# Will this change to a Trainium2 kernel pass its check?

The kernel runs 3 model parts in a row (swinl, fnetl, tinyllama) on the 8 cores of one Trainium2 chip. It is written with Tile and Bass and kept as a source tree under src/, which a build step joins into one file. The check builds it, runs it in the instruction-level simulator with the race detector on, and compares the outputs with a reference. The source before the change passes.

## The change

~~~diff
--- a/src/common/exchange.py
+++ b/src/common/exchange.py
@@ -29,4 +29,6 @@
         self._send(name, out, mine, None, rearrange="R (S p) n -> S (R p) n")
     def slices(self, name, mine):
         self._send(name, self.kn[name][:], mine, None, rearrange="R p S f -> S p R f")
+    def columns(self, name, mine):
+        self._send(name, self.kn[name][:], mine, None, repeat="R p j f -> S p j R f")
 
--- a/src/common/newton.py
+++ b/src/common/newton.py
@@ -11,4 +11,11 @@
         nc.vector.scalar_tensor_tensor(t, y, x, y, ALU.mult, ALU.mult)
         nc.vector.tensor_scalar(t, t, -0.5, 1.5, ALU.mult, ALU.add)
         nc.vector.tensor_tensor(y, y, t, ALU.mult)
+def wide(nc, y, x, t):
+    guess(nc, y, x)
+    for _ in range(3):
+        nc.vector.tensor_tensor(t, y, y, ALU.mult)
+        nc.vector.tensor_tensor(t, t, x, ALU.mult)
+        nc.vector.tensor_scalar(t, t, -0.5, 1.5, ALU.mult, ALU.add)
+        nc.vector.tensor_tensor(y, y, t, ALU.mult)
 
--- a/src/common/stream.py
+++ b/src/common/stream.py
@@ -6,13 +6,14 @@
         self.sems = [kn.tc.alloc_semaphore(f"stream{i}") for i in range(RING)]
         self.scratch = kn.nc.dram_tensor("stream_gate", [16, 2], mybir.dt.bfloat16)
         self.gates = 0
-    def issue(self, loads):
+    def issue(self, loads, queue=None):
+        queue = queue or self.kn.nc.sync
         for tile, parts, *more in loads:
             sem = self.sems[self.count % RING]
             self.count += 1
             with self.kn.tc.tile_critical(done={(sem, 16 * len(parts)): [tile[:], *more]}):
                 for out, src in parts:
-                    self.kn.nc.sync.dma_start(out=out, in_=src).then_inc(sem, 16)
+                    queue.dma_start(out=out, in_=src).then_inc(sem, 16)
     def gate(self, tile):
         self.kn.nc.sync.dma_start(out=self.scratch[self.gates : self.gates + 1, :], in_=tile[0:1, 0:2])
         self.gates += 1
--- a/src/common/vectors.py
+++ b/src/common/vectors.py
@@ -29,6 +29,6 @@
     evac.copy(nc, "v", cols[:, :n], ps[:])
     return views(kn, cols, names)
 def runs(kn, loaded, cols, names):
-    kn.nc.gpsimd.tensor_copy(cols[:], loaded[:])
+    kn.nc.vector.tensor_copy(cols[:], loaded[:])
     return views(kn, cols, names)
 
--- a/src/fnetl/norms.py
+++ b/src/fnetl/norms.py
@@ -1,6 +1,7 @@
+from src.common import newton
 from src.common.kinds import ACT, ALU, F32, P
 from src.common.norm import rsqrt
-from src.fnetl.config import CH, KT, LAST
+from src.fnetl.config import CH, EPS, KT, LAST
 WIDTH = {"last": CH, "rest": LAST}
 def center(kn, part, bank, square):
     nc, w, v = kn.nc, WIDTH[part], kn["v_" + part]
@@ -21,4 +22,20 @@
     r = kn.new("r_" + part)
     rsqrt(nc, r[:], ps[:], kn["eps6"][:])
     nc.vector.tensor_tensor(kn.new("n_" + part)[:], kn["c_" + part][:], r[:].unsqueeze(1).broadcast_to([P, KT, w]), ALU.mult)
+def scale_rest(kn, banks):
+    nc, part, r, diag = kn.nc, "rest", kn.new("r_rest"), kn.new("r_diag")
+    chunks = LAST // CH
+    ps = kn.psum("var_ps", [CH, chunks], F32, banks[0])
+    for c in range(chunks):
+        for k in range(KT):
+            nc.tensor.matmul(ps[:, c : c + 1], kn["sq_rest"][:, k, c * CH : (c + 1) * CH], kn["mean_w"][:, 0:1], start=k == 0, stop=k == KT - 1)
+    x, y, t = (r[:, i * chunks : (i + 1) * chunks] for i in range(3))
+    nc.vector.tensor_scalar(x, ps[:], EPS, None, ALU.add)
+    newton.wide(nc, y, x, t)
+    for c in range(chunks):
+        nc.vector.tensor_scalar(diag[:, c, :], kn["ident"][:CH, :CH], y[:, c : c + 1], None, ALU.mult)
+    wide = kn.psum("scale_ps", [P, LAST], F32, banks[1])
+    for c in range(chunks):
+        nc.tensor.matmul(wide[:, c * CH : (c + 1) * CH], kn["ones_f32"][:], diag[:, c, :], start=True, stop=True)
+    nc.vector.tensor_tensor(kn.new("n_" + part)[:], kn["c_" + part][:], wide[:].unsqueeze(1).broadcast_to([P, KT, LAST]), ALU.mult)
 
--- a/src/fnetl/out.py
+++ b/src/fnetl/out.py
@@ -3,10 +3,9 @@
     for j in range(4):
         src = kn["quad_rest"][32 * j : 32 * j + SH].rearrange("p c f -> p (c f)")
         kn.ex.gather(f"quad_all{j}", src)
-def y1_rest(kn):
+def y1_rest(kn, queues):
     for j in range(4):
         for c in range(3):
             dst = kn.outs[1][c * CH : (c + 1) * CH, j * QUAD : (j + 1) * QUAD].rearrange("(r p) f -> p r f", p=SH)
-            queue = kn.nc.sync if (j + c) % 2 == 0 else kn.nc.scalar
-            queue.dma_start(out=dst, in_=kn[f"quad_all{j}"][:, :, c * QUAD : (c + 1) * QUAD])
+            queues[(j + c) % len(queues)].dma_start(out=dst, in_=kn[f"quad_all{j}"][:, :, c * QUAD : (c + 1) * QUAD])
 
--- a/src/fnetl/plan.py
+++ b/src/fnetl/plan.py
@@ -8,15 +8,15 @@
     "f_up": ([P, KT, FF], BF16, "start", "t_down"),
     "f_down": ([P, FT, D], BF16, "start", "t_down"),
     "f_run": ([P, FT], BF16, "start", "f_dft"),
-    "f_runs": ([P, FT], F32, "f_dft", "f_norm"),
+    "f_runs": ([P, FT], F32, "s_proj", "f_norm"),
     "f_rows": ([16, P], BF16, "start", "f_dft"),
-    "f_cols": ([P, 16], F32, "f_dft", "f_norm"),
-    "f_bcol": ([P, KT], BF16, "f_dft", "f_dft"),
-    "f_bias": ([P, FT], F32, "f_dft", "t_down"),
-    "diag": ([P, KT, P], BF16, "f_dft", "t_down"),
-    "mean_w": ([P, P], BF16, "s_mlp", "t_mid"),
-    "sel": ([98, 32], BF16, "s_mlp", "end"),
-    "quad_mean": ([P, P], F32, "s_mlp", "end"),
+    "f_cols": ([P, 16], F32, "s_proj", "f_norm"),
+    "f_bcol": ([P, KT], BF16, "s_proj", "f_dft"),
+    "f_bias": ([P, FT], F32, "s_proj", "t_down"),
+    "diag": ([P, KT, P], BF16, "s_proj", "t_down"),
+    "mean_w": ([P, P], BF16, "start", "t_up"),
+    "sel": ([98, 32], BF16, "start", "end"),
+    "quad_mean": ([P, P], F32, "start", "end"),
     "quad_g": ([P, 2, QUAD], BF16, "start", "end"),
     "g_last": ([P, 2, CH], BF16, "f_dft", "f_dft"),
     "xT_last": ([P, CH], BF16, "f_dft", "f_dft"),
@@ -33,9 +33,11 @@
     "sq_last": ([P, KT, CH], BF16, "f_norm", "f_norm"),
     "sq_rest": ([P, KT, LAST], BF16, "f_sum", "t_up"),
     "r_last": ([P, CH], F32, "f_norm", "f_norm"),
-    "r_rest": ([P, LAST], F32, "f_sum", "t_up"),
+    "r_rest": ([CH, 9], F32, "t_up", "t_up"),
+    "r_diag": ([CH, 3, CH], F32, "t_up", "t_up"),
+    "ones_f32": ([CH, P], F32, "start", "t_up"),
     "n_last": ([P, KT, CH], BF16, "f_norm", "f_mlp"),
-    "n_rest": ([P, KT, LAST], BF16, "f_sum", "t_down"),
+    "n_rest": ([P, KT, LAST], BF16, "t_up", "t_down"),
     "hid_last": ([P, FT, CH], BF16, "f_mlp", "f_mlp"),
     "hid_rest": ([P, FT, LAST], BF16, "t_mid", "t_down"),
     "quad_rest": ([P, 3, QUAD], BF16, "t_rest", "end"),
@@ -48,6 +50,6 @@
     PLAN[f"q_mv{_i}"] = ([P, 8], F32, "f_sum" if _last else "t_rest", "f_sum" if _last else "t_rest")
     PLAN[f"q_n{_i}"] = ([P, QUAD], F32, "f_sum" if _last else "t_rest", "f_sum" if _last else "t_rest")
     PLAN[f"quad_all{_i}"] = ([SH, CORES, 3 * QUAD], BF16, "t_rest", "end")
-PLAN["sel_wide"] = ([CH, CORES, SH], F32, "s_mlp", "s_mlp")
-PLAN["quad_wide"] = ([P, 7, P], F32, "s_mlp", "s_mlp")
+PLAN["sel_wide"] = ([CH, CORES, SH], F32, "start", "s_attn")
+PLAN["quad_wide"] = ([P, 7, P], F32, "start", "s_attn")
 
--- a/src/fnetl/prep.py
+++ b/src/fnetl/prep.py
@@ -4,6 +4,7 @@
 def constants(kn):
     nc = kn.nc
     nc.vector.memset(kn.new("mean_w")[:], 1.0 / D)
+    nc.vector.memset(kn.new("ones_f32")[:], 1.0)
     sel, wide = kn.new("sel"), kn.new("sel_wide")
     nc.vector.memset(sel[:], 0.0)
     nc.gpsimd.memset(wide[:], 1.0)
--- a/src/schedule.py
+++ b/src/schedule.py
@@ -15,9 +15,10 @@
 from src.tinyllama import plan as t_plan
 PHASES = (
     ["spread0", "spread1", "spread2", "late_all"],
-    ["early_all", "late_got0", "late_got1", "late_got2", "g_all_last", "v_last", "g_all_rest", *(f"early_got{r}" for r in range(4)), "got3", "zT", "v_rest"],
-    ["x_rows", "hid_all0", "hid_all1", "early_got4", "got0", "got1", "got2", "y2"],
-    ["y0_rows", *(f"quad_all{j}" for j in range(4))],
+    ["early_all", "late_got0", "late_got1", "late_got2", "g_all_last", "v_last", "g_all_rest"]
+    + ["early_got0", "early_got1", "got3", "v_rest", "early_got2", "zT", "early_got3", "early_got4"],
+    ["hid_all0", "hid_all1", "y0_rows", "x_rows", "got0", "got1", "y2", "got2"],
+    [f"quad_all{j}" for j in range(4)],
 )
 PLAN = {**consts.PLAN, **warm.PLAN, **s_plan.PLAN, **f_plan.PLAN, **t_plan.PLAN}
 def run(tc, ins, outs):
@@ -35,45 +36,49 @@
     warm.make(kn)
     warm.spin(kn, 10, 7)
     ex.open(PHASES[0])
-    s_load.late_small(kn)
     stream.issue(s_load.weights(kn, ("w_k", "w_q")))
     swinl.begin(kn)
-    warm.spin(kn, 8, 7)
-    stream.issue(s_load.bias(kn, 0))
+    warm.spin(kn, 6, 7)
     stream.issue(s_load.weights(kn, ("w_v",)))
     stream.issue(s_load.bias(kn, 1))
     stream.issue(s_load.bias(kn, 2))
     stream.issue(s_load.spread_tokens(kn))
     stream.issue(s_load.weights(kn, ("w_o", "w_up", "w_down")))
+    s_load.late_small(kn)
     spread.perm(kn)
     spread.slides(kn)
     spread.sel16(kn)
     f_load.small(kn)
     t_load.small(kn)
+    prep.constants(kn)
     stream.issue(f_load.weights(kn))
-    stream.issue(t_load.gate_up(kn))
-    stream.issue(t_load.down(kn))
+    gate_up_loads = t_load.gate_up(kn)
+    stream.issue(gate_up_loads[:4])
     swinl.attention(kn)
+    stream.gate(kn["late_all"][:, 0, :])
+    stream.issue(gate_up_loads[4:6])
+    ex.open(PHASES[1])
     proj.early(kn)
     tables.use(kn, tables.GELU)
-    ex.open(PHASES[1])
+    proj.send_early(kn)
     f_load.bias_rows(kn, (3,))
-    proj.send_early(kn)
-    prep.constants(kn)
-    warm.spin(kn, 16, 5)
+    prep.columns(kn)
+    t_load.columns(kn)
+    warm.spin(kn, 10, 5)
+    prep.fold(kn, 6)
+    dft.negate_sin(kn)
     swinl.late(kn)
-    swinl.early_up(kn, (0, 3))
-    swinl.late_sum(kn)
-    dft.negate_sin(kn)
+    fold.unit(kn, 0, 0, "gsgs")
+    swinl.late_sum(kn, [lambda: swinl.early_up(kn, (0, 3), (0,)), lambda: swinl.early_up(kn, (0, 3), (1,))])
     dft.tokens(kn, "last", (1, 2, 3))
+    fold.unit(kn, 1, 0, "gsgs")
+    swinl.early_up(kn, (0, 3), (2,))
     swinl.early_up(kn, (3, 5))
     tables.use(kn, tables.LN_EXP)
-    prep.columns(kn)
-    t_load.columns(kn)
-    fold.unit(kn, 0, 0, "gsgs")
     dft.features(kn, "last", 4)
-    prep.fold(kn, 5)
-    fold.unit(kn, 1, 0, "gsgs")
+    stream.gate(kn["v_last"][:, 0, :])
+    stream.issue(gate_up_loads[6:])
+    stream.issue(t_load.down(kn))
     dft.tokens(kn, "rest", (1, 2, 3), behind="v_last")
     norms.center(kn, "last", 0, "s")
     swinl.early_down(kn, 0, (6, 7))
@@ -86,48 +91,51 @@
     tables.use(kn, tables.LN_EXP)
     fold.unit(kn, 0, 1, "gsgs")
     dft.features(kn, "rest", 1)
-    swinl.early_down(kn, 2, (2, 3))
     ps = sums.total(kn, 3, 0)
     sums.norm(kn, 3, ps, 7, kn.new("z_own")[:], tables=True)
+    swinl.early_down(kn, 2, (2, 3))
     handover.send(kn, 7)
+    tables.use(kn, tables.SILU)
     fold.unit(kn, 1, 1, "gsgs")
     swinl.early_down(kn, 3, (5, 6))
+    swinl.early_down(kn, 4, (3, 4))
+    ex.open(PHASES[2])
     gate_up.begin(kn)
     gate_up.in_order(kn)
     norms.center(kn, "rest", 7, "v")
     ps0 = gate_up.matmuls(kn, 0)
     gate_up.mean_square(kn)
-    ex.open(PHASES[2])
-    norms.scale(kn, "rest", 5)
-    tables.use(kn, tables.SILU)
     gate_up.hidden(kn, 0, ps0)
-    s_sums.send_rows_late(kn)
     ps1 = gate_up.matmuls(kn, 1)
     gate_up.turn_and_send(kn, 0)
     gate_up.hidden(kn, 1, ps1)
     gate_up.turn_and_send(kn, 1)
     tables.use(kn, tables.GELU)
+    norms.scale_rest(kn, (0, 1))
+    s_sums.early(kn, (2, 3), "vs")
+    s_sums.send_rows_early(kn)
+    s_sums.send_rows_late(kn)
     f_load.bias_rows(kn, (0, 1, 2))
-    swinl.early_down(kn, 4, (0, 1))
-    f_mlp.up(kn, "rest", (2, 3))
-    for ch in range(3):
-        f_mlp.down(kn, "rest", ch, kn.new(f"part{ch}"), ((0, 1), (2, 3), (4, 5))[ch], "vs")
-        sums.send(kn, ch)
+    f_mlp.up(kn, "rest", (4, 5))
+    f_mlp.down(kn, "rest", 0, kn.new("part0"), (0, 1), "vs")
+    sums.send(kn, 0)
     y2 = down.begin(kn)
     down.half(kn, y2, 0)
+    f_mlp.down(kn, "rest", 1, kn.new("part1"), (2, 3), "vs")
+    sums.send(kn, 1)
     down.half(kn, y2, 1)
     down.finish(kn, y2)
+    f_mlp.down(kn, "rest", 2, kn.new("part2"), (4, 5), "vs")
+    sums.send(kn, 2)
+    s_sums.rows_early(kn, kn.nc.sync)
+    s_sums.rows_late(kn, kn.nc.scalar)
+    handover.y1_rows(kn, 0, "s")
     ex.open(PHASES[3])
     kn.new("quad_rest")
     for ch in range(3):
         ps = sums.total(kn, ch, 1 + ch)
         sums.norm(kn, ch, ps, 4, kn["quad_rest"][:, ch, :])
     out.send_rest(kn)
-    s_sums.early(kn, (5, 6), "vs")
-    s_sums.send_rows_early(kn)
-    handover.y1_rows(kn, 0, "s")
-    s_sums.rows_late(kn)
-    out.y1_rest(kn)
-    s_sums.rows_early(kn)
+    out.y1_rest(kn, (kn.nc.sync, kn.nc.scalar))
     ex.close()
 
--- a/src/swinl/layer.py
+++ b/src/swinl/layer.py
@@ -1,12 +1,13 @@
 from src.common import vectors, warm
 from src.common.kinds import F32, P
-from src.swinl import mlp, norms, order, proj, qkv, sums
+from src.swinl import load, mlp, norms, order, proj, qkv, sums
 from src.swinl.attention import Attention
 from src.swinl.config import BLOCKS, BLOCKS2, FT, LATE, RUNS, RUNS2
 def begin(kn):
     cols = vectors.runs(kn, kn["s_run"], kn.new("s_runs"), RUNS)
     norms.first_stats(kn)
     norms.first_turn(kn, cols)
+    kn.stream.issue(load.bias(kn, 0), kn.nc.scalar)
     kn.s_cols = vectors.blocks(kn, kn["s_rows"], kn.new("s_cols"), BLOCKS, 7)
     qkv.begin(kn)
 def attention(kn):
@@ -27,13 +28,15 @@
         out = kn.new(f"late_part{r}")
         mlp.down(kn, "late", r, out, ((5, 0), (1, 2), (3, 4))[r], "vs")
         mlp.send_late(kn, r, out)
-def late_sum(kn):
+def late_sum(kn, between):
     ps = kn.psum("x_ps", [P, LATE, P], F32, 5)
     kn.new("x")
     for r in range(LATE):
         sums.late(kn, r, ps, "v")
-def early_up(kn, tiles):
-    for m in range(FT):
+        if r < len(between):
+            between[r]()
+def early_up(kn, tiles, ms=range(FT)):
+    for m in ms:
         mlp.up(kn, "early", tiles, m, (6, 7, 0)[m])
 def early_down(kn, r, banks):
     out = kn.new(f"early_part{r}")
--- a/src/swinl/load.py
+++ b/src/swinl/load.py
@@ -16,13 +16,13 @@
     return [(x, [(x[r * SH : (r + 1) * SH, :], kn.ins["swinl_x"][bass.ds(kn.pid * SH + r * P, SH), :]) for r in range(CORES)])]
 def small(kn):
     q = kn.nc.scalar
-    vectors.load_runs(kn, q, kn.new("s_run"), RUNS)
     first = BIAS_ZERO - (P - 1) - kn.half * OWN
     table = kn.new("table")
     for a in range(3):
         for i in range(2):
             src = bass.AP(kn.ins["swinl_pos_bias"], first + (8 * a + 4 * i) * BIAS_ROW, [[BIAS_ROW, 4], [1, BIAS_SPAN]])
             q.dma_start(out=table[4 * a : 4 * a + 4, i, :], in_=src)
+    vectors.load_runs(kn, q, kn.new("s_run"), RUNS)
     vectors.load_blocks(kn, q, kn.new("s_rows"), BLOCKS)
 def late_small(kn):
     q = kn.nc.gpsimd
--- a/src/swinl/plan.py
+++ b/src/swinl/plan.py
@@ -13,20 +13,20 @@
     "pb1": ([P, UNITS // 3, WINDOW, 2], BF16, "start", "s_attn"),
     "pb2": ([P, UNITS // 3, WINDOW, 2], BF16, "start", "s_attn"),
     "w_up": ([P, KT, FF], BF16, "start", "f_mlp"),
-    "w_down": ([P, FT, D], BF16, "start", "t_mid"),
+    "w_down": ([P, FT, D], BF16, "start", "t_up"),
     "perm": ([P, P], BF16, "start", "s_proj"),
-    "perm_early": ([P, 96], BF16, "start", "t_rest"),
-    "slide": ([P, SLIDE], BF16, "start", "s_norm"),
+    "perm_early": ([P, 96], BF16, "start", "t_up"),
+    "slide": ([P, SLIDE], BF16, "start", "s_attn"),
     "own_slide": ([P, P], BF16, "start", "t_up"),
     "table": ([UNITS, 2, BIAS_SPAN], BF16, "start", "s_attn"),
     "pairs": ([UNITS, BIAS_SPAN, 2], BF16, "start", "s_attn"),
     "b_down": ([P, D], BF16, "start", "s_proj"),
-    "sel16": ([P, 2, 32], BF16, "start", "t_rest"),
-    "sel16_wide": ([P, CORES, SH], F32, "start", "s_norm"),
+    "sel16": ([P, 2, 32], BF16, "start", "t_up"),
+    "sel16_wide": ([P, CORES, SH], F32, "start", "s_attn"),
     "s_rows": ([12, P], BF16, "start", "s_attn"),
     "s_rows2": ([6, P], BF16, "start", "s_attn"),
     "s_run": ([P, 12], BF16, "start", "s_norm"),
-    "s_run2": ([P, 15], BF16, "start", "s_norm"),
+    "s_run2": ([P, 15], BF16, "start", "s_attn"),
     "s_cols": ([P, 12], F32, "start", "s_attn"),
     "s_cols2": ([P, 6], F32, "start", "s_attn"),
     "s_runs": ([P, 12], F32, "start", "s_norm"),
@@ -39,20 +39,20 @@
     "kT": ([P, KT, WINDOW], BF16, "s_attn", "s_attn"),
     "v": ([P, 2, HEADS, DIM + 1], BF16, "s_attn", "s_attn"),
     "mixT": ([P, KT, P], BF16, "s_attn", "s_proj"),
-    "x1b": ([P, D], BF16, "s_proj", "t_rest"),
+    "x1b": ([P, D], BF16, "s_proj", "t_up"),
     "h2": ([P, D], BF16, "s_proj", "s_proj"),
     "h2_late": ([P, KT, LATE * SH], BF16, "s_proj", "s_mlp"),
     "h2_early": ([P, KT, EARLY * SH], BF16, "s_proj", "f_dft"),
     "late_all": ([P, CORES, KT * LATE * SH], BF16, "start", "s_mlp"),
     "early_all": ([P, CORES, KT * EARLY * SH], BF16, "s_proj", "f_mlp"),
     "hid_late": ([P, FT, LATE * P], BF16, "s_mlp", "s_mlp"),
-    "hid_early": ([P, FT, EARLY * P], BF16, "s_mlp", "t_mid"),
+    "hid_early": ([P, FT, EARLY * P], BF16, "s_mlp", "t_up"),
     "x": ([P, LATE, P], BF16, "s_mlp", "end"),
     "bn": ([P, 3, 2, 6], F32, "s_norm", "s_proj"),
     "mv": ([P, 3, 4], F32, "s_norm", "s_proj"),
-    "x_rows": ([P, CORES, LATE * P], BF16, "t_up", "end"),
-    "y0_rows": ([EARLY * SH, CORES, D], BF16, "t_rest", "end"),
-    "y0_early": ([EARLY * SH, D], BF16, "t_rest", "end"),
+    "x_rows": ([P, LATE, CORES, P], BF16, "t_up", "end"),
+    "y0_rows": ([EARLY * SH, CORES, D], BF16, "t_up", "end"),
+    "y0_early": ([EARLY * SH, D], BF16, "t_up", "end"),
 }
 for _i in range(E_RING):
     PLAN[f"e{_i}"] = ([P, 2, WINDOW], BF16, "s_attn", "s_attn")
@@ -66,6 +66,6 @@
     PLAN[f"late_part{_i}"] = ([P, WIDE], BF16, "s_mlp", "f_dft")
     PLAN[f"late_got{_i}"] = ([P, CORES, P], BF16, "s_proj", "s_mlp")
 for _i in range(EARLY):
-    PLAN[f"early_part{_i}"] = ([P, D], BF16, "f_norm", "t_mid")
-    PLAN[f"early_got{_i}"] = ([P, D], BF16, "s_proj" if _i < 4 else "t_up", "t_rest")
+    PLAN[f"early_part{_i}"] = ([P, D], BF16, "s_mlp", "t_up")
+    PLAN[f"early_got{_i}"] = ([P, D], BF16, "s_proj", "t_up")
 
--- a/src/swinl/sums.py
+++ b/src/swinl/sums.py
@@ -17,15 +17,14 @@
         evac.copy(nc, engines[n], out[:, a:b], ps[: EARLY * SH, :])
 def send_rows_early(kn):
     kn.ex.gather("y0_rows", kn["y0_early"][:])
-def rows_early(kn):
+def rows_early(kn, queue):
     dst = kn.outs[0][: EARLY * P, :].rearrange("(r s i) f -> r i s f", r=EARLY, i=SH)
     for r in range(EARLY):
-        kn.nc.sync.dma_start(out=dst[r], in_=kn["y0_rows"][SH * r : SH * (r + 1)])
+        queue.dma_start(out=dst[r], in_=kn["y0_rows"][SH * r : SH * (r + 1)])
 def send_rows_late(kn):
-    kn.ex.gather("x_rows", kn["x"][:].rearrange("p r f -> p (r f)"))
-def rows_late(kn):
+    kn.ex.columns("x_rows", kn["x"][:])
+def rows_late(kn, queue):
     for r in range(LATE):
         first = (EARLY + r) * P
-        dst = kn.outs[0][first : first + P, :].rearrange("p (c f) -> p c f", f=P)
-        kn.nc.sync.dma_start(out=dst, in_=kn["x_rows"][:, : D // P, r * P : (r + 1) * P])
+        queue.dma_start(out=kn.outs[0][first : first + P, :], in_=kn["x_rows"][:, r, : D // P, :].rearrange("p c f -> p (c f)"))
 
--- a/src/tinyllama/plan.py
+++ b/src/tinyllama/plan.py
@@ -2,7 +2,7 @@
 from src.tinyllama.config import CHUNK, HALF, KT, OUT, SH, TOK, ZK
 PLAN = {
     "t_rows": ([KT, P], BF16, "start", "f_dft"),
-    "t_cols": ([P, KT], F32, "f_dft", "t_up"),
+    "t_cols": ([P, KT], F32, "s_proj", "t_up"),
     "t_mean": ([P, 1], BF16, "start", "t_up"),
     "zT_own": ([P, ZK, SH], BF16, "f_sum", "f_sum"),
     "z_own": ([P, 256], BF16, "f_sum", "f_sum"),
~~~

## Review

The diff rewrites the order of calls in src/schedule.py, moves ex.open(PHASES[1]), and shifts many lifetimes in the three plan.py files. Which calls stand in the unchanged lines of run, and at which points do stages begin, so that the new lifetimes can be set against the calls that touch the tiles?

~~~text
$ cat -n src/schedule.py | sed -n '1,80p'
1	from contextlib import ExitStack
2	from src.common import consts, tables, warm
3	from src.common.context import Kernel
4	from src.fnetl import dft, norms, out, prep, sums
5	from src.fnetl import load as f_load
6	from src.fnetl import mlp as f_mlp
7	from src.fnetl import plan as f_plan
8	from src.swinl import layer as swinl
9	from src.swinl import proj, spread
10	from src.swinl import load as s_load
11	from src.swinl import plan as s_plan
12	from src.swinl import sums as s_sums
13	from src.tinyllama import down, fold, gate_up, handover
14	from src.tinyllama import load as t_load
15	from src.tinyllama import plan as t_plan
16	PHASES = (
17	    ["spread0", "spread1", "spread2", "late_all"],
18	    ["early_all", "late_got0", "late_got1", "late_got2", "g_all_last", "v_last", "g_all_rest", *(f"early_got{r}" for r in range(4)), "got3", "zT", "v_rest"],
19	    ["x_rows", "hid_all0", "hid_all1", "early_got4", "got0", "got1", "got2", "y2"],
20	    ["y0_rows", *(f"quad_all{j}" for j in range(4))],
21	)
22	PLAN = {**consts.PLAN, **warm.PLAN, **s_plan.PLAN, **f_plan.PLAN, **t_plan.PLAN}
23	def run(tc, ins, outs):
24	    with ExitStack() as stack:
25	        kn = Kernel(tc, ins, outs, stack, PLAN)
26	        stack.enter_context(tc.manual_schedule())
27	        stages(kn)
28	def stages(kn):
29	    stream, ex = kn.stream, kn.ex
30	    tables.use(kn, tables.LN_EXP)
31	    stream.issue(s_load.tokens(kn))
32	    s_load.small(kn)
33	    consts.make(kn)
34	    s_load.bias_table(kn)
35	    warm.make(kn)
36	    warm.spin(kn, 10, 7)
37	    ex.open(PHASES[0])
38	    s_load.late_small(kn)
39	    stream.issue(s_load.weights(kn, ("w_k", "w_q")))
40	    swinl.begin(kn)
41	    warm.spin(kn, 8, 7)
42	    stream.issue(s_load.bias(kn, 0))
43	    stream.issue(s_load.weights(kn, ("w_v",)))
44	    stream.issue(s_load.bias(kn, 1))
45	    stream.issue(s_load.bias(kn, 2))
46	    stream.issue(s_load.spread_tokens(kn))
47	    stream.issue(s_load.weights(kn, ("w_o", "w_up", "w_down")))
48	    spread.perm(kn)
49	    spread.slides(kn)
50	    spread.sel16(kn)
51	    f_load.small(kn)
52	    t_load.small(kn)
53	    stream.issue(f_load.weights(kn))
54	    stream.issue(t_load.gate_up(kn))
55	    stream.issue(t_load.down(kn))
56	    swinl.attention(kn)
57	    proj.early(kn)
58	    tables.use(kn, tables.GELU)
59	    ex.open(PHASES[1])
60	    f_load.bias_rows(kn, (3,))
61	    proj.send_early(kn)
62	    prep.constants(kn)
63	    warm.spin(kn, 16, 5)
64	    swinl.late(kn)
65	    swinl.early_up(kn, (0, 3))
66	    swinl.late_sum(kn)
67	    dft.negate_sin(kn)
68	    dft.tokens(kn, "last", (1, 2, 3))
69	    swinl.early_up(kn, (3, 5))
70	    tables.use(kn, tables.LN_EXP)
71	    prep.columns(kn)
72	    t_load.columns(kn)
73	    fold.unit(kn, 0, 0, "gsgs")
74	    dft.features(kn, "last", 4)
75	    prep.fold(kn, 5)
76	    fold.unit(kn, 1, 0, "gsgs")
77	    dft.tokens(kn, "rest", (1, 2, 3), behind="v_last")
78	    norms.center(kn, "last", 0, "s")
79	    swinl.early_down(kn, 0, (6, 7))
80	    norms.scale(kn, "last", 5)
~~~

The old run passes one PLAN to Kernel; lines 31-80 show the order of calls but no marker of a stage. The plan hunks change the begin and end names of many tiles. Which file places tiles from these names?

~~~text
$ grep -rnE 'arena|Arena|STAGES|stages import|def (open|new|psum|gather|columns|slices|_send|close|gate|spread)|def (constants|columns|fold|wide|mean_square|in_order|turn_and_send|y1_rows|send|total|begin)\(' src
src/swinl/proj.py:6:def begin(kn):
src/swinl/layer.py:6:def begin(kn):
src/swinl/load.py:14:def spread_tokens(kn):
src/swinl/qkv.py:5:def begin(kn):
src/common/stages.py:1:STAGES = (
src/common/stages.py:6:    return STAGES.index(stage)
src/common/arena.py:3:from src.common.stages import index
src/common/arena.py:29:class Arena:
src/common/arena.py:33:        self.sbuf = stack.enter_context(tc.tile_pool(name="arena", bufs=1))
src/common/arena.py:40:    def psum(self, name, shape, dtype, bank):
src/common/stream.py:16:    def gate(self, tile):
src/common/exchange.py:7:    def open(self, names):
src/common/exchange.py:16:    def close(self):
src/common/exchange.py:20:    def _send(self, name, out, mine, behind, **pattern):
src/common/exchange.py:25:    def gather(self, name, mine, behind=None):
src/common/exchange.py:30:    def slices(self, name, mine):
src/common/context.py:1:from src.common.arena import Arena
src/common/context.py:7:        self.arena = Arena(tc, stack, plan)
src/common/context.py:11:    def new(self, name):
src/common/context.py:12:        self.t[name] = self.arena[name]
src/common/context.py:16:    def psum(self, name, shape, dtype, bank):
src/common/context.py:17:        return self.arena.psum(name, shape, dtype, bank)
src/tinyllama/down.py:6:def begin(kn):
src/tinyllama/handover.py:4:def send(kn, bank):
src/tinyllama/handover.py:14:def y1_rows(kn, bank, eng):
src/tinyllama/load.py:9:def columns(kn):
src/tinyllama/load.py:11:def gate_up(kn):
src/tinyllama/gate_up.py:6:def in_order(kn):
src/tinyllama/gate_up.py:12:def mean_square(kn):
src/tinyllama/gate_up.py:32:def turn_and_send(kn, n):
src/tinyllama/gate_up.py:40:def begin(kn):
src/build.py:3:The modules import each other as usual, by full path: "from src.common.arena import place", "from src.common import arena".
src/fnetl/sums.py:4:def send(kn, i):
src/fnetl/sums.py:6:def total(kn, i, bank):
src/fnetl/prep.py:4:def constants(kn):
src/fnetl/prep.py:19:def columns(kn):
src/fnetl/prep.py:27:def fold(kn, bank):
~~~

That grep showed src/common/arena.py importing index from src/common/stages.py, and Kernel holding an Arena built from the plan. The lifetimes in the plan hunks decide what shares bytes there. How does place assign bytes, and what happens when it runs out?

~~~text
$ cat -n src/common/arena.py | sed -n '1,60p'
1	import concourse.bass as bass
2	from concourse import mybir
3	from src.common.stages import index
4	SBUF_BYTES = 208 * 1024 - 512
5	BANK_BYTES = 2048
6	ALIGN = 64
7	def nbytes(shape, dtype):
8	    n = mybir.dt.size(dtype)
9	    for d in shape[1:]:
10	        n *= d
11	    return -(-n // ALIGN) * ALIGN
12	def place(plan):
13	    todo = sorted(plan, key=lambda n: (index(plan[n][2]), -nbytes(*plan[n][:2])))
14	    done, where, top = [], {}, 0
15	    for name in todo:
16	        shape, dtype, first, last = plan[name]
17	        size, a, b = nbytes(shape, dtype), index(first), index(last)
18	        taken = sorted((o, o + s) for o, s, x, y in done if x <= b and a <= y)
19	        at = 0
20	        for lo, hi in taken:
21	            if at + size <= lo:
22	                break
23	            at = max(at, hi)
24	        done.append((at, size, a, b))
25	        where[name] = at
26	        top = max(top, at + size)
27	    assert top <= SBUF_BYTES, f"the plan needs {top} bytes per partition, {SBUF_BYTES} are there"
28	    return where, top
29	class Arena:
30	    def __init__(self, tc, stack, plan):
31	        self.plan = plan
32	        self.where, self.top = place(plan)
33	        self.sbuf = stack.enter_context(tc.tile_pool(name="arena", bufs=1))
34	        self.banks = stack.enter_context(tc.tile_pool(name="banks", bufs=1, space=bass.MemoryType.PSUM))
35	        self.count = 0
36	    def __getitem__(self, name):
37	        shape, dtype, _, _ = self.plan[name]
38	        self.count += 1
39	        return self.sbuf.tile(shape, dtype, name=f"{name}_{self.count}", offset=self.where[name])
40	    def psum(self, name, shape, dtype, bank):
41	        assert 0 <= bank < 8
42	        self.count += 1
43	        return self.banks.tile(shape, dtype, name=f"{name}_{self.count}", offset=bank * BANK_BYTES)
~~~

Lines 12-28 give the first gap at 64-byte steps among tiles whose stage ranges meet, and assert the total against 212480 bytes. Stage names are compared through index in src/common/stages.py. In what order do the stages run there, which decides every changed range in the plan hunks?

~~~text
$ cat -n src/common/stages.py | sed -n '1,10p'
1	STAGES = (
2	    "start", "s_norm", "s_attn", "s_proj", "s_mlp",
3	    "f_dft", "f_norm", "f_mlp", "f_sum", "t_up", "t_mid", "t_down", "t_rest", "end",
4	)
5	def index(stage):
6	    return STAGES.index(stage)
~~~

The order is start, s_norm, s_attn, s_proj, s_mlp, f_dft, f_norm, f_mlp, f_sum, t_up, t_mid, t_down, t_rest, end. prep.constants moves before swinl.attention and prep.columns before swinl.late, and the plan hunks move their tiles. Which tiles, engines and PSUM banks do constants, columns and fold in src/fnetl/prep.py allocate, read and write?

~~~text
$ cat -n src/fnetl/prep.py | sed -n '1,50p'
1	from src.common import vectors
2	from src.common.kinds import ALU, CORES, F32, P, X
3	from src.fnetl.config import BLOCKS, CH, D, FT, KT, RUNS, SH
4	def constants(kn):
5	    nc = kn.nc
6	    nc.vector.memset(kn.new("mean_w")[:], 1.0 / D)
7	    sel, wide = kn.new("sel"), kn.new("sel_wide")
8	    nc.vector.memset(sel[:], 0.0)
9	    nc.gpsimd.memset(wide[:], 1.0)
10	    nc.gpsimd.affine_select(wide[:], wide[:], [[-SH, CORES], [-1, SH]], ALU.is_equal, 0.0, base=0, channel_multiplier=1)
11	    with nc.allow_low_precision("0 or 1"):
12	        nc.vector.tensor_reduce(sel[:CH, :SH], wide[:].rearrange("p r t -> p t r"), X, ALU.add)
13	    nc.vector.memset(sel[96:98, :SH], 1.0)
14	    quad, q4 = kn.new("quad_mean"), kn.new("quad_wide")
15	    nc.gpsimd.memset(q4[:], 0.25)
16	    for d in range(7):
17	        nc.gpsimd.affine_select(q4[:, d, :], q4[:, d, :], [[-1, P]], ALU.is_equal, 0.0, base=32 * (d - 3), channel_multiplier=1)
18	    nc.vector.tensor_reduce(quad[:], q4[:].rearrange("p d j -> p j d"), X, ALU.add)
19	def columns(kn):
20	    nc = kn.nc
21	    kn.f_cols = vectors.blocks(kn, kn["f_rows"], kn.new("f_cols"), BLOCKS, 7)
22	    kn.f_runs = vectors.runs(kn, kn["f_run"], kn.new("f_runs"), RUNS)
23	    nc.vector.tensor_copy(kn.new("f_bcol")[:], kn.f_cols["fnetl_b_a0"])
24	    diag = kn.new("diag")
25	    for k in range(KT):
26	        nc.vector.tensor_scalar(diag[:, k, :], kn["ident"][:], kn.f_cols["fnetl_g_a0"][:, k : k + 1], 1.0 / CORES, ALU.mult, ALU.mult)
27	def fold(kn, bank):
28	    nc, up = kn.nc, kn["f_up"]
29	    ps = kn.psum("fold_ps", [P, FT], F32, bank)
30	    for m in range(FT):
31	        for k in range(KT):
32	            nc.tensor.matmul(ps[:, m : m + 1], up[:, k, m::FT], kn["f_bcol"][:, k : k + 1], start=k == 0, stop=k == KT - 1)
33	    nc.vector.tensor_tensor(kn.new("f_bias")[:], ps[:], kn.f_runs["fnetl_b_m0up"], ALU.add)
34	    for k in range(KT):
35	        nc.vector.tensor_scalar(up[:, k, :], up[:, k, :], kn.f_cols["fnetl_g_a0"][:, k : k + 1], None, ALU.mult)
~~~

constants allocates mean_w, sel, sel_wide, quad_mean and quad_wide, works on vector and gpsimd, and takes no bank. Open hazards: shared bytes through changed stages, v_rest read after PHASES[2] opens, scale_rest reading tiles ending at t_up after gate_up.hidden, ring semaphores across queues, gates blocking sync. Which ranges do v_rest, c_rest and the other fnetl tiles have?

~~~text
$ cat -n src/fnetl/plan.py | sed -n '1,53p'
1	from src.common.kinds import BF16, CORES, F32, P
2	from src.fnetl.config import CH, D, FF, FT, KT, LAST, QUAD, SH, TOK, TT
3	PLAN = {
4	    "cd0": ([P, KT, P], BF16, "start", "f_sum"),
5	    "cd1": ([P, KT, P], BF16, "start", "f_sum"),
6	    "ct0": ([P, TT, TOK], BF16, "start", "f_norm"),
7	    "ct1": ([P, TT, TOK], BF16, "start", "f_norm"),
8	    "f_up": ([P, KT, FF], BF16, "start", "t_down"),
9	    "f_down": ([P, FT, D], BF16, "start", "t_down"),
10	    "f_run": ([P, FT], BF16, "start", "f_dft"),
11	    "f_runs": ([P, FT], F32, "f_dft", "f_norm"),
12	    "f_rows": ([16, P], BF16, "start", "f_dft"),
13	    "f_cols": ([P, 16], F32, "f_dft", "f_norm"),
14	    "f_bcol": ([P, KT], BF16, "f_dft", "f_dft"),
15	    "f_bias": ([P, FT], F32, "f_dft", "t_down"),
16	    "diag": ([P, KT, P], BF16, "f_dft", "t_down"),
17	    "mean_w": ([P, P], BF16, "s_mlp", "t_mid"),
18	    "sel": ([98, 32], BF16, "s_mlp", "end"),
19	    "quad_mean": ([P, P], F32, "s_mlp", "end"),
20	    "quad_g": ([P, 2, QUAD], BF16, "start", "end"),
21	    "g_last": ([P, 2, CH], BF16, "f_dft", "f_dft"),
22	    "xT_last": ([P, CH], BF16, "f_dft", "f_dft"),
23	    "g_all_last": ([P, CORES, 2 * CH], BF16, "s_proj", "f_dft"),
24	    "vT_last": ([P, CH], BF16, "f_dft", "f_norm"),
25	    "g_rest": ([P, 2, LAST], BF16, "f_norm", "f_mlp"),
26	    "xT_rest": ([P, LAST], BF16, "f_norm", "f_sum"),
27	    "g_all_rest": ([P, CORES, 2 * LAST], BF16, "s_proj", "f_sum"),
28	    "vT_rest": ([P, LAST], BF16, "f_sum", "t_up"),
29	    "v_last": ([P, KT, CH], BF16, "s_proj", "f_norm"),
30	    "v_rest": ([P, KT, LAST], BF16, "s_proj", "t_up"),
31	    "c_last": ([P, KT, CH], BF16, "f_norm", "f_norm"),
32	    "c_rest": ([P, KT, LAST], BF16, "f_sum", "t_up"),
33	    "sq_last": ([P, KT, CH], BF16, "f_norm", "f_norm"),
34	    "sq_rest": ([P, KT, LAST], BF16, "f_sum", "t_up"),
35	    "r_last": ([P, CH], F32, "f_norm", "f_norm"),
36	    "r_rest": ([P, LAST], F32, "f_sum", "t_up"),
37	    "n_last": ([P, KT, CH], BF16, "f_norm", "f_mlp"),
38	    "n_rest": ([P, KT, LAST], BF16, "f_sum", "t_down"),
39	    "hid_last": ([P, FT, CH], BF16, "f_mlp", "f_mlp"),
40	    "hid_rest": ([P, FT, LAST], BF16, "t_mid", "t_down"),
41	    "quad_rest": ([P, 3, QUAD], BF16, "t_rest", "end"),
42	}
43	for _i in range(4):
44	    _last = _i == 3
45	    PLAN[f"part{_i}"] = ([CH, D], BF16, "f_mlp" if _last else "t_down", "f_sum" if _last else "t_rest")
46	    PLAN[f"got{_i}"] = ([98, D], BF16, "s_proj" if _last else "t_up", "f_sum" if _last else "t_rest")
47	    PLAN[f"q_bn{_i}"] = ([P, 6], F32, "f_sum" if _last else "t_rest", "f_sum" if _last else "t_rest")
48	    PLAN[f"q_mv{_i}"] = ([P, 8], F32, "f_sum" if _last else "t_rest", "f_sum" if _last else "t_rest")
49	    PLAN[f"q_n{_i}"] = ([P, QUAD], F32, "f_sum" if _last else "t_rest", "f_sum" if _last else "t_rest")
50	    PLAN[f"quad_all{_i}"] = ([SH, CORES, 3 * QUAD], BF16, "t_rest", "end")
51	PLAN["sel_wide"] = ([CH, CORES, SH], F32, "s_mlp", "s_mlp")
52	PLAN["quad_wide"] = ([P, 7, P], F32, "s_mlp", "s_mlp")
~~~

v_rest, c_rest and sq_rest last to t_up, so center and scale_rest after PHASES[2] opens keep their bytes from t_up tiles; part0 to part2 begin at t_down and hid_rest and f_down end there. No answer is complete without the tinyllama tiles: which begin at t_mid or t_rest and where are they allocated, since early tiles are read after hidden, and hid_rest and f_down now also after down.finish?

~~~text
$ grep -rnE '\(\[|kn\.new\(|PLAN\[|kn\.ex\.|kn\.psum\(|return |^def (down|gate_up)' src/tinyllama
src/tinyllama/down.py:7:    return kn.psum("y2_ps", [TOK, OUT], F32, BANK)
src/tinyllama/down.py:21:    nc, out = kn.nc, kn.new("t_out")
src/tinyllama/down.py:23:    kn.ex.gather("y2", out[:])
src/tinyllama/handover.py:5:    nc, ps = kn.nc, kn.psum("zT_ps", [P, 2, P], BF16, bank)
src/tinyllama/handover.py:8:    own = kn.new("zT_own")
src/tinyllama/handover.py:11:    kn.ex.gather("zT", own[:].rearrange("p k t -> p (k t)"))
src/tinyllama/handover.py:13:    return kn["zT"][:].rearrange("p r (k t) -> p k r t", t=SH)
src/tinyllama/handover.py:15:    nc, ps = kn.nc, kn.psum("y1_ps", [TOK, ZK, P], BF16, bank)
src/tinyllama/handover.py:18:    rows = kn.new("y1_rows")
src/tinyllama/plan.py:4:    "t_rows": ([KT, P], BF16, "start", "f_dft"),
src/tinyllama/plan.py:5:    "t_cols": ([P, KT], F32, "f_dft", "t_up"),
src/tinyllama/plan.py:6:    "t_mean": ([P, 1], BF16, "start", "t_up"),
src/tinyllama/plan.py:7:    "zT_own": ([P, ZK, SH], BF16, "f_sum", "f_sum"),
src/tinyllama/plan.py:8:    "z_own": ([P, 256], BF16, "f_sum", "f_sum"),
src/tinyllama/plan.py:9:    "zT": ([P, CORES, ZK * SH], BF16, "s_proj", "t_up"),
src/tinyllama/plan.py:10:    "z": ([P, ZK, TOK], BF16, "t_up", "t_rest"),
src/tinyllama/plan.py:11:    "z_sq": ([P, ZK, TOK], BF16, "t_up", "t_up"),
src/tinyllama/plan.py:12:    "t_rms": ([TOK, 3], F32, "t_up", "t_up"),
src/tinyllama/plan.py:13:    "t_silu": ([TOK, 2, HALF], F32, "t_up", "t_up"),
src/tinyllama/plan.py:14:    "t_hid": ([TOK, 2, HALF], BF16, "t_up", "t_up"),
src/tinyllama/plan.py:15:    "t_out": ([TOK, OUT], BF16, "t_down", "t_down"),
src/tinyllama/plan.py:16:    "y2": ([TOK, CORES, OUT], BF16, "t_up", "end"),
src/tinyllama/plan.py:17:    "y1_rows": ([TOK, ZK * P], BF16, "t_rest", "end"),
src/tinyllama/plan.py:20:    PLAN[f"t_hidT{_i}"] = ([P, 3, TOK], BF16, "start", "t_mid")
src/tinyllama/plan.py:21:    PLAN[f"hid_all{_i}"] = ([P, CORES, 3 * TOK], BF16, "t_up", "t_down")
src/tinyllama/plan.py:24:        PLAN[f"wg{_i}{_c}"] = ([P, CHUNK, 2 * HALF], BF16, "start", "t_up")
src/tinyllama/plan.py:25:    PLAN[f"wd{_i}"] = ([P, CORES, 3, OUT], BF16, "start", "t_down")
src/tinyllama/load.py:5:    vectors.load_blocks(kn, kn.nc.gpsimd, kn.new("t_rows"), ["tinyllama_g_m"])
src/tinyllama/load.py:6:    kn.nc.vector.memset(kn.new("t_mean")[:], 2.0 / D)
src/tinyllama/load.py:8:        kn.nc.gpsimd.memset(kn.new(f"t_hidT{n}")[:], 0.0)
src/tinyllama/load.py:10:    kn.t_g = vectors.blocks(kn, kn["t_rows"], kn.new("t_cols"), ["tinyllama_g_m"], 7)["tinyllama_g_m"]
src/tinyllama/load.py:11:def gate_up(kn):
src/tinyllama/load.py:16:                t = kn.new(f"wg{i}{x}")
src/tinyllama/load.py:18:    return out
src/tinyllama/load.py:19:def down(kn):
src/tinyllama/load.py:23:        t, full = kn.new(f"wd{n}"), HALF // 3
src/tinyllama/load.py:27:    return out
src/tinyllama/gate_up.py:7:    nc, z, zT = kn.nc, kn.new("z"), views(kn)
src/tinyllama/gate_up.py:11:    nc.scalar.activation(kn.new("z_sq")[:], z[:], ACT.Square)
src/tinyllama/gate_up.py:13:    nc, ps = kn.nc, kn.psum("ms_ps", [TOK, 1], F32, MS_BANK)
(46 lines in all)
~~~

No tinyllama tile begins at t_mid; hid_rest, the t_mid tile of the diff's plans, comes with f_mlp.up after scale_rest and s_sums.early, and y1_rows (t_rest) after part2. Two hazards from those lines remain: y2_ps in BANK now spans f_mlp.down 1, which stands between the two halves, and units are folded before gate_up_loads[6:]. Which bank, load order and unit ranges hold?

~~~text
$ grep -rnE 'BANK|wg|wd|for .* in |def (unit|gate_up|down|half|hidden|matmuls)|CHUNK|out\.append|parts|import|out = |KT' src/tinyllama
src/tinyllama/down.py:1:import concourse.bass as bass
src/tinyllama/down.py:2:from src.common import evac
src/tinyllama/down.py:3:from src.common.kinds import CORES, F32, P
src/tinyllama/down.py:4:from src.tinyllama.config import OUT, PARTS, TOK
src/tinyllama/down.py:5:BANK = 7
src/tinyllama/down.py:7:    return kn.psum("y2_ps", [TOK, OUT], F32, BANK)
src/tinyllama/down.py:9:    for i in range(2):
src/tinyllama/down.py:12:def half(kn, ps, n):
src/tinyllama/down.py:14:    for r in range(CORES):
src/tinyllama/down.py:15:        for c, kk in enumerate(PARTS):
src/tinyllama/down.py:17:            kn.nc.tensor.matmul(ps[:], every[:kk, r, c * TOK : (c + 1) * TOK], kn[f"wd{n}"][:kk, r, c, :], start=n + r + c == 0, stop=last)
src/tinyllama/down.py:21:    nc, out = kn.nc, kn.new("t_out")
src/tinyllama/handover.py:1:from src.common import evac
src/tinyllama/handover.py:2:from src.common.kinds import BF16, P
src/tinyllama/handover.py:3:from src.tinyllama.config import SH, TOK, ZK
src/tinyllama/handover.py:6:    for i in range(2):
src/tinyllama/handover.py:9:    for i in range(2):
src/tinyllama/handover.py:16:    for k in range(ZK):
src/tinyllama/config.py:2:KT = 16
src/tinyllama/config.py:3:CHUNK = 4
src/tinyllama/plan.py:1:from src.common.kinds import BF16, CORES, F32, P
src/tinyllama/plan.py:2:from src.tinyllama.config import CHUNK, HALF, KT, OUT, SH, TOK, ZK
src/tinyllama/plan.py:4:    "t_rows": ([KT, P], BF16, "start", "f_dft"),
src/tinyllama/plan.py:5:    "t_cols": ([P, KT], F32, "f_dft", "t_up"),
src/tinyllama/plan.py:19:for _i in range(2):
src/tinyllama/plan.py:22:for _i in range(2):
src/tinyllama/plan.py:23:    for _c in range(KT // CHUNK):
src/tinyllama/plan.py:24:        PLAN[f"wg{_i}{_c}"] = ([P, CHUNK, 2 * HALF], BF16, "start", "t_up")
src/tinyllama/plan.py:25:    PLAN[f"wd{_i}"] = ([P, CORES, 3, OUT], BF16, "start", "t_down")
src/tinyllama/fold.py:1:from src.common.kinds import ACT, ALU
src/tinyllama/fold.py:2:from src.tinyllama.config import CHUNK, ZK
src/tinyllama/fold.py:3:HALFWAY = ZK // CHUNK
src/tinyllama/fold.py:5:    second = kn[f"wg{i}{c + HALFWAY}"]
src/tinyllama/fold.py:6:    for k in range(CHUNK):
src/tinyllama/fold.py:7:        at, g = second[:, k, :], kn.t_g[:, ZK + c * CHUNK + k : ZK + c * CHUNK + k + 1]
src/tinyllama/fold.py:13:    first, second = kn[f"wg{i}{c}"], kn[f"wg{i}{c + HALFWAY}"]
src/tinyllama/fold.py:14:    for k in range(CHUNK):
src/tinyllama/fold.py:15:        at, g = first[:, k, :], kn.t_g[:, c * CHUNK + k : c * CHUNK + k + 1]
src/tinyllama/fold.py:17:def unit(kn, i, c, engines):
src/tinyllama/load.py:1:from src.common import vectors
(75 lines in all)
~~~

BANK is 7, so the (2, 3) and (4, 5) of f_mlp.down spare y2_ps. Fold lines 3-13 pair wg chunk c with c + HALFWAY; the load order was cut off. ex.columns passes a new rearrange with repeat, and opens move before proj.early and gate_up.begin. What does _send do with repeat, and what does open do?

~~~text
$ cat -n src/common/exchange.py | sed -n '1,35p'
1	from contextlib import ExitStack
2	from src.common.kinds import GROUP
3	from src.common.order import wait_for
4	class Exchange:
5	    def __init__(self, kn):
6	        self.kn, self.block, self.sems, self.marks, self.phase = kn, None, {}, {}, 0
7	    def open(self, names):
8	        kn = self.kn
9	        self.close()
10	        self.block, self.phase = ExitStack(), self.phase + 1
11	        outs = [kn.new(n)[:] for n in names]
12	        self.cc = self.block.enter_context(
13	            kn.tc.collective(replica_groups=GROUP, shared_outs=outs, sems=len(names), stream=f"phase{self.phase % 2}")
14	        )
15	        self.sems = dict(zip(names, self.cc.sems))
16	    def close(self):
17	        if self.block is not None:
18	            self.block.close()
19	            self.block = None
20	    def _send(self, name, out, mine, behind, **pattern):
21	        inc = self.cc.remote_dma_broadcast_einops(out, mine, remote_sem=self.sems[name], **pattern)
22	        if behind is not None:
23	            wait_for(self.kn.tc, self.cc.last_trigger, self.marks[behind], "send behind an arrival")
24	        self.marks[name] = self.cc.wait_inc(self.sems[name], inc, acquire=[out])
25	    def gather(self, name, mine, behind=None):
26	        self._send(name, self.kn[name][:], mine, behind, repeat="R p f -> S p R f")
27	    def scatter_rows(self, name, mine, rows=None):
28	        out = self.kn[name][:] if rows is None else self.kn[name][:rows]
29	        self._send(name, out, mine, None, rearrange="R (S p) n -> S (R p) n")
30	    def slices(self, name, mine):
31	        self._send(name, self.kn[name][:], mine, None, rearrange="R p S f -> S p R f")
~~~

open closes the former phase's block, and _send looks a name up in the sems of the open phase, with the repeat passed to remote_dma_broadcast_einops. So late_all must be sent before open(PHASES[1]), now ahead of proj.early, or the name is missing. Where is it sent, and which tiles do qkv, proj and attention allocate and read there?

~~~text
$ grep -rnE 'ex\.(gather|slices|scatter)|proj\.(begin|late|early)|qkv\.begin|kn\["(s_|slide|own_slide|sel16|perm|x1b|mixT)|^def (begin|early|late|send_early|attention)|kn\.new\(("[a-wyz]|")' src/swinl
src/swinl/sums.py:4:def late(kn, r, ps, eng):
src/swinl/sums.py:9:def early(kn, banks, engines):
src/swinl/sums.py:10:    nc, out = kn.nc, kn.new("y0_early")
src/swinl/sums.py:13:        nc.tensor.matmul(ps[:], kn["perm_early"][:], kn["x1b"][:, a:b], start=True, stop=False)
src/swinl/sums.py:16:            nc.tensor.matmul(ps[at : at + 32, :], kn["sel16"][:, r % 2, :], kn[f"early_got{r}"][:, a:b], start=False, stop=r % 2 == 1 or r == EARLY - 1)
src/swinl/sums.py:19:    kn.ex.gather("y0_rows", kn["y0_early"][:])
src/swinl/sums.py:25:    kn.ex.gather("x_rows", kn["x"][:].rearrange("p r f -> p (r f)"))
src/swinl/proj.py:6:def begin(kn):
src/swinl/proj.py:10:        nc.tensor.matmul(ps[:], kn["one_row"][:], kn["s_flat"][:, a:b], start=True, stop=False)
src/swinl/proj.py:11:        nc.tensor.matmul(ps[:], kn["perm"][:], kn["x_mine"][:, a:b], start=False, stop=False)
src/swinl/proj.py:13:            nc.tensor.matmul(ps[:], kn["mixT"][:, k, :], kn["w_o"][:, k, a:b], start=False, stop=False)
src/swinl/proj.py:18:            nc.tensor.matmul(ps[:], kn["mixT"][:, k, :], kn["w_o"][:, k, a:b], start=False, stop=k == KT - 1)
src/swinl/proj.py:21:    h2 = kn.new("h2")
src/swinl/proj.py:28:    late, early = kn.new("h2_late"), kn.new("h2_early")
src/swinl/proj.py:37:    kn.ex.gather("late_all", late[:].rearrange("p k t -> p (k t)"))
src/swinl/proj.py:38:def early(kn):
src/swinl/proj.py:46:    x1b = kn.new("x1b")
src/swinl/proj.py:49:def send_early(kn):
src/swinl/proj.py:50:    kn.ex.gather("early_all", kn["h2_early"][:].rearrange("p k t -> p (k t)"), behind="late_all")
src/swinl/layer.py:6:def begin(kn):
src/swinl/layer.py:7:    cols = vectors.runs(kn, kn["s_run"], kn.new("s_runs"), RUNS)
src/swinl/layer.py:10:    kn.s_cols = vectors.blocks(kn, kn["s_rows"], kn.new("s_cols"), BLOCKS, 7)
src/swinl/layer.py:11:    qkv.begin(kn)
src/swinl/layer.py:12:def attention(kn):
src/swinl/layer.py:13:    kn.s_cols2 = vectors.blocks(kn, kn["s_rows2"], kn.new("s_cols2"), BLOCKS2, 7)
src/swinl/layer.py:14:    kn.s_runs2 = vectors.runs(kn, kn["s_run2"], kn.new("s_runs2"), RUNS2)
src/swinl/layer.py:17:    proj.begin(kn)
src/swinl/layer.py:22:def late(kn):
src/swinl/layer.py:23:    kn.new("hid_late"), kn.new("hid_early")
src/swinl/layer.py:30:def late_sum(kn):
src/swinl/layer.py:32:    kn.new("x")
src/swinl/layer.py:35:def early_up(kn, tiles):
src/swinl/layer.py:38:def early_down(kn, r, banks):
src/swinl/spread.py:5:    t, e = kn.new("perm"), kn.new("perm_early")
src/swinl/spread.py:12:    nc, t = kn.nc, kn.new("slide")
src/swinl/spread.py:16:    nc.vector.tensor_copy(kn.new("own_slide")[:], t[:, bass.ds(SLIDE_AT - kn.pid * SH, P)])
src/swinl/spread.py:18:    nc, sel, wide = kn.nc, kn.new("sel16"), kn.new("sel16_wide")
src/swinl/mlp.py:20:            nc.tensor.matmul(ps[:], kn["own_slide"][quad : quad + 32, :], kn["x1b"][quad : quad + 32, a:b], start=False, stop=True)
src/swinl/mlp.py:25:    kn.ex.slices(f"late_got{r}", part[:].rearrange("p (s f) -> p s f", f=P))
src/swinl/mlp.py:26:def send_early(kn, r, part):
(59 lines in all)
~~~

src/swinl/proj.py:37 sends late_all and lines 38-48 are a separate early; which function holds line 37 was not shown, nor qkv's tiles. The s_sums.early inputs of lines 13-16 last to t_up. Next, from layer.py:11 and the stream hunk: which tiles start in s_attn or end at s_norm, what does qkv allocate, and how large is RING?

~~~text
$ grep -rnE '\bRING\b|"s_attn", "|"s_norm"\)|"s_norm", "|new\(f?"(q|k|v|x[TA-Z_]|h)[A-Za-z0-9_]*"\)|proj\.[a-z_]+\(|^(EPS|CH|LAST|FT|KT|MAGIC) =|def guess|spread[0-9{]' src
src/swinl/proj.py:21:    h2 = kn.new("h2")
src/swinl/proj.py:28:    late, early = kn.new("h2_late"), kn.new("h2_early")
src/swinl/config.py:2:KT = 6
src/swinl/config.py:9:FT = 3
src/swinl/config.py:10:EPS = 1e-5
src/swinl/layer.py:17:    proj.begin(kn)
src/swinl/layer.py:20:    proj.finish(kn)
src/swinl/layer.py:21:    proj.turn(kn)
src/swinl/layer.py:23:    kn.new("hid_late"), kn.new("hid_early")
src/swinl/plan.py:5:    "x_win0": ([P, D], BF16, "start", "s_norm"),
src/swinl/plan.py:6:    "x_win1": ([P, D], BF16, "start", "s_norm"),
src/swinl/plan.py:19:    "slide": ([P, SLIDE], BF16, "start", "s_norm"),
src/swinl/plan.py:25:    "sel16_wide": ([P, CORES, SH], F32, "start", "s_norm"),
src/swinl/plan.py:28:    "s_run": ([P, 12], BF16, "start", "s_norm"),
src/swinl/plan.py:29:    "s_run2": ([P, 15], BF16, "start", "s_norm"),
src/swinl/plan.py:32:    "s_runs": ([P, 12], F32, "start", "s_norm"),
src/swinl/plan.py:35:    "h0": ([P, D], BF16, "s_norm", "s_norm"),
src/swinl/plan.py:36:    "h1": ([P, D], BF16, "s_norm", "s_norm"),
src/swinl/plan.py:37:    "hT": ([P, KT, WINDOW], BF16, "s_norm", "s_attn"),
src/swinl/plan.py:38:    "qT": ([P, KT, OWN], BF16, "s_attn", "s_attn"),
src/swinl/plan.py:39:    "kT": ([P, KT, WINDOW], BF16, "s_attn", "s_attn"),
src/swinl/plan.py:40:    "v": ([P, 2, HEADS, DIM + 1], BF16, "s_attn", "s_attn"),
src/swinl/plan.py:41:    "mixT": ([P, KT, P], BF16, "s_attn", "s_proj"),
src/swinl/plan.py:51:    "bn": ([P, 3, 2, 6], F32, "s_norm", "s_proj"),
src/swinl/plan.py:52:    "mv": ([P, 3, 4], F32, "s_norm", "s_proj"),
src/swinl/plan.py:58:    PLAN[f"e{_i}"] = ([P, 2, WINDOW], BF16, "s_attn", "s_attn")
src/swinl/plan.py:59:    PLAN[f"top{_i}"] = ([P, 2], F32, "s_attn", "s_attn")
src/swinl/plan.py:61:    PLAN[f"eT{_i}"] = ([P, 2, 2, P], BF16, "s_attn", "s_attn")
src/swinl/plan.py:62:    PLAN[f"inv{_i}"] = ([P, 8], F32, "s_attn", "s_attn")
src/swinl/plan.py:63:    PLAN[f"mix{_i}"] = ([P, 256], BF16, "s_attn", "s_proj")
src/swinl/plan.py:64:    PLAN[f"spread{_i}"] = ([P, 256], BF16, "start", "s_proj")
src/swinl/attention.py:48:        kn.ex.scatter_rows(f"spread{rnd}", mix[:])
src/swinl/attention.py:53:            nc.tensor.matmul(ps[:, i, :], kn[f"spread{rnd}"][:, i * P : (i + 1) * P], kn["perm"][:], start=True, stop=True)
src/swinl/load.py:15:    x = kn.new("x_mine")
src/swinl/qkv.py:6:    kn.new("qT"), kn.new("kT")
src/swinl/qkv.py:7:    v = kn.new("v")
src/swinl/norms.py:21:    kn.new("bn"), kn.new("mv"), kn.new("hT")
src/schedule.py:17:    ["spread0", "spread1", "spread2", "late_all"],
src/schedule.py:57:    proj.early(kn)
src/schedule.py:61:    proj.send_early(kn)
(56 lines in all)
~~~

qT, kT and v (qkv.py:6-7) start at s_attn, before spread and constants allocate; slide, sel16_wide, s_run2, sel_wide and quad_wide now reach s_attn, so place keeps them apart. late_all is sent at proj.py:37, above early. RING was cut off. Does fnetl's config define the EPS that norms imports, and what are RING, the sizes and guess?

~~~text
$ grep -rnE 'RING *=|RING,.*=|EPS *=|EPS,.*=|eps6|def guess|^(CH|LAST|FT|KT|SH|HALF|OUT|D|FF|TOK|ZK|TT|SLIDE|OWN|WINDOW|BIAS_SPAN|UNITS|QUAD|CORES|LATE|EARLY)\b.*=' src
src/swinl/config.py:1:D = 768
src/swinl/config.py:2:KT = 6
src/swinl/config.py:5:WINDOW = 256
src/swinl/config.py:6:UNITS = 12
src/swinl/config.py:7:OWN = 128
src/swinl/config.py:8:FF = 384
src/swinl/config.py:9:FT = 3
src/swinl/config.py:10:EPS = 1e-5
src/swinl/config.py:14:BIAS_SPAN = 384
src/swinl/config.py:16:SH = 16
src/swinl/config.py:17:LATE, EARLY = 3, 5
src/swinl/plan.py:3:E_RING, T_RING = 4, 3
src/common/stream.py:2:RING = 8
src/common/kinds.py:8:CORES = 8
src/common/consts.py:7:    "eps6": ([P, 1], F32, "start", "end"),
src/common/consts.py:18:    nc.vector.memset(kn.new("eps6")[:], 1e-6)
src/common/newton.py:5:def guess(nc, y, x):
src/tinyllama/config.py:1:D = 2048
src/tinyllama/config.py:2:KT = 16
src/tinyllama/config.py:4:ZK = 8
src/tinyllama/config.py:5:TOK = 96
src/tinyllama/config.py:6:SH = 12
src/tinyllama/config.py:7:EPS = 1e-6
src/tinyllama/config.py:8:FF = 704
src/tinyllama/config.py:9:HALF = 352
src/tinyllama/config.py:11:OUT = 256
src/fnetl/config.py:1:D = 1024
src/fnetl/config.py:2:KT = 8
src/fnetl/config.py:3:TOK = 384
src/fnetl/config.py:4:TT = 3
src/fnetl/config.py:5:FT = 4
src/fnetl/config.py:6:FF = 512
src/fnetl/config.py:7:EPS = 1e-6
src/fnetl/config.py:8:CH = 96
src/fnetl/config.py:9:SH = 12
src/fnetl/config.py:10:LAST = 288
src/fnetl/config.py:11:QUAD = 256
src/fnetl/norms.py:22:    rsqrt(nc, r[:], ps[:], kn["eps6"][:])
~~~

fnetl/config.py:7 defines EPS = 1e-6, equal to the eps6 of consts.py:18; CH is 96 and LAST 288, giving three chunks in r_rest [96, 9]; RING is 8; guess's body was not shown. The shared ring semaphore across two queues, and the wait semantics of gates, stay open. Does the changed kernel pass?

## Verdict

1. The change reorders calls, opens phases earlier, moves prep.constants before attention, replaces the rest scale, and issues bias 0 on scalar.
2. Shared bytes: arena.py:18 separates overlapping stage ranges. qkv.py:6-7 allocates qT, kT, v (s_attn, swinl/plan.py:38-40) before constants. sel_wide and quad_wide now run start to s_attn, as do slide, sel16_wide and s_run2; closed.
3. PHASES[2] earlier: v_rest, c_rest, sq_rest and zT last to t_up (fnetl/plan.py:30-34, tinyllama/plan.py:9), so its t_up tiles cannot cover them; closed.
4. PHASES[1] before proj.early: late_all is sent at proj.py:37, above early at 38, likely in turn, called by attention (layer.py:21); otherwise exchange.py:21 would lack its name.
5. y2_ps uses bank 7 (down.py:5), while f_mlp.down 1 between its halves takes 2 and 3, and f_mlp.down 2 after down.finish takes 4 and 5; closed.
6. scale_rest: EPS matches eps6, 288/96 gives three chunks, and the ones product broadcasts y. guess and the number of Newton steps needed were not read.
7. Open: RING is 8, so bias 0 on scalar can share a semaphore with a later sync load; stream lines show no explicit order. Tile likely orders it. The gates, the repeat pattern of columns, fold's load order and the total of arena.py:27 also stay unproved.
8. The heaviest risk is placement, which the extended ranges likely settle.

Forecast: passes.

## The check

~~~text
tile_stack_swinl_fnetl_tinyllama.py: 45 modules, 1334 lines
Relative error of output 0 in the simulator: 4.618e-03
Relative error of output 1 in the simulator: 6.329e-03
Relative error of output 2 in the simulator: 7.771e-03
1 passed
~~~

## What the pass rests on

The check passed: one test passed with errors between 4.618e-03 and 7.771e-03, so no hazard fired. The stage ranges in the plan, which place honours for tiles allocated after qT, kT and v, seem to carry most of the safety. How does the library treat a tile allocated at an offset whose bytes a live tile still holds?

~~~text
$ grep -rnE 'waiting for tile slot|overlap|released|offset: |Core .* deadlock|def release|use after|already released' lib/concourse
(library or docs, not printed)
~~~

The passing run gives three outputs within tolerance and leaves the cause of its safety to the source. grep had shown qkv.py:6-7 allocating qT, kT and v inside swinl.begin, ahead of prep.constants. Which writes of these tiles follow in src/swinl/qkv.py?

~~~text
$ cat -n src/swinl/qkv.py | sed -n '1,45p'
1	import concourse.bass as bass
2	from src.common import evac
3	from src.common.kinds import ALU, F32, P
4	from src.swinl.config import DIM, HALVES, KT, OWN, SCALE, WINDOW
5	def begin(kn):
6	    kn.new("qT"), kn.new("kT")
7	    v = kn.new("v")
8	    kn.nc.vector.memset(v[:, :, :, DIM : DIM + 1], 1.0)
9	def query(kn, cols, m, bank):
10	    nc, ps = kn.nc, kn.psum("q_ps", [P, OWN], F32, bank)
11	    for k in range(KT):
12	        nc.tensor.matmul(ps[:], kn["w_q"][:, k, m * P : (m + 1) * P], kn["hT"][:, k, bass.ds(kn.half * OWN, OWN)], start=k == 0, stop=k == KT - 1)
13	    nc.vector.tensor_scalar(kn["qT"][:, m, :], ps[:], cols["swinl_b_q"][:, m : m + 1], SCALE, ALU.add, ALU.mult)
14	def key(kn, cols, m, bank, eng):
15	    nc, ps = kn.nc, kn.psum("k_ps", [P, WINDOW], F32, bank)
16	    for k in range(KT):
17	        nc.tensor.matmul(ps[:], kn["w_k"][:, k, m * P : (m + 1) * P], kn["hT"][:, k, :], start=k == 0, stop=k == KT - 1)
18	    evac.add(nc, eng, kn["kT"][:, m, :], ps[:], cols["swinl_b_k"][:, m : m + 1])
19	def value(kn, t, n, bank, eng):
20	    nc, (a, b) = kn.nc, HALVES[n]
21	    ps = kn.psum("v_ps", [P, b - a], F32, bank)
22	    for k in range(KT):
23	        nc.tensor.matmul(ps[:], kn["hT"][:, k, t * P : (t + 1) * P], kn["w_v"][:, k, a:b], start=k == 0, stop=k == KT - 1)
24	    evac.copy(nc, eng, kn["v"][:, t, a // DIM : b // DIM, :DIM], ps[:].rearrange("p (h d) -> p h d", d=DIM))
~~~

qkv.py:5-8 memsets v's last column in begin, while key and value write kT and v at lines 18 and 24, in later functions that keep the old handles. The previous grep pointed to lib/concourse/tile_rust.pyi:128 and 174. What do the lines around them state about an offset that meets a live tile and about when a tile is released?

~~~text
$ cat -n lib/concourse/tile_rust.pyi | sed -n '98,177p'
(library or docs, not printed)
~~~

Lines 98-177 of tile_rust.pyi list the offset parameter of tile and a release method without saying what overlap does. The docs folder has pages on Tile. Do they say whether a tile placed at an offset waits for earlier tiles on those bytes, and how a tile's last access relates to its release?

~~~text
$ grep -rnE 'offset=|[Rr]elease|deadlock' docs
(library or docs, not printed)
~~~

docs/trainium-docs/programming-models/02-tile.md:48 says that, for tiles placed with offset=, a first write is held back until the last use of the tiles written earlier on those bytes, so order of first writes decides; v is first written at qkv.py:8, kT later. Line 246 makes a tile's release depend on all its accessors, and line 281 says that, inside one pool, writing where a former tile lay waits for the users of that former tile. Do any src/common tiles ending by s_norm leave a gap for v?

~~~text
$ grep -rnE '\(\[.*"(start|s_norm|s_attn|s_proj|s_mlp|end)"' src/common
src/common/warm.py:2:PLAN = {"zeros": ([P, 512], BF16, "start", "end")}
src/common/consts.py:3:    "ident": ([P, P], BF16, "start", "end"),
src/common/consts.py:4:    "mirror": ([P, P], BF16, "start", "s_attn"),
src/common/consts.py:5:    "one_row": ([1, P], BF16, "start", "end"),
src/common/consts.py:6:    "eps5": ([P, 1], F32, "start", "end"),
src/common/consts.py:7:    "eps6": ([P, 1], F32, "start", "end"),
~~~

Among the src/common tiles shown none ends at s_norm, so the gap of quad_wide, 7 * 128 * 4 = 3584 bytes, would be the likely place of v once its last stage falls to s_norm. v is first written at qkv.py:8, ahead of constants. Does the build then find a cycle between quad_wide's memset and attention?

The last stage s_attn of quad_wide keeps place from giving its 3584 bytes to v, which qkv.begin allocates and memsets before prep.constants. With s_norm, v likely takes this gap as the largest s_attn tile. The first gpsimd memset of quad_wide then waits for v's release, v's last readers stand in attention, and attention's vector work stands behind the tensor_reduce of prep.py:19, which waits for quad_wide. Tile's scheduler should find that cycle of tile slots at the build, so this is likely a deadlock.

~~~diff
--- a/src/fnetl/plan.py
+++ b/src/fnetl/plan.py
@@ -51,5 +51,5 @@
     PLAN[f"q_n{_i}"] = ([P, QUAD], F32, "f_sum" if _last else "t_rest", "f_sum" if _last else "t_rest")
     PLAN[f"quad_all{_i}"] = ([SH, CORES, 3 * QUAD], BF16, "t_rest", "end")
 PLAN["sel_wide"] = ([CH, CORES, SH], F32, "start", "s_attn")
-PLAN["quad_wide"] = ([P, 7, P], F32, "start", "s_attn")
+PLAN["quad_wide"] = ([P, 7, P], F32, "start", "s_norm")
 
~~~

A deadlock at the build is likely: Tile's scheduler should report core 0 stuck on tile slots, with quad_wide waiting for the release of v, and the simulator should not run.

~~~text
tile_stack_swinl_fnetl_tinyllama.py: 45 modules, 1334 lines
E   concourse.bass_interp.DeadlockException: Deadlock detected!
E   Tile k_ps_86_442 (needed by I-443, InstMatmult from src/swinl/qkv.py:17) is waiting for a slot of tag 'offset=14336 bytes=2048 bufs=1 align_bytes=32' of pool 'banks' (bufs=1); all of that tag's slots are held by vec_ps_82_428.
E   Tile quad_wide_66_363 (needed by I-364, InstMemset from src/fnetl/prep.py:16) is waiting for a slot of tag 'offset=148992 bytes=3584 bufs=1 align_bytes=32' of pool 'arena' (bufs=1); live tiles on the bytes of that tag's free slots: v_35_236.
E   If the tiles on a line above must be live at the same time, raise bufs= for their tag or give some of them another tag.
E   If tiles on the same bytes must be live at the same time, give one of them other bytes, for example with offset= or a larger ring window.
Core 0 deadlocked waiting for tile slot k_ps_86_442 (space=PSUM, bytes=262144, tag=Some("offset=14336 bytes=2048 bufs=1 align_bytes=32_banks_98")) in I-443
Core 0 deadlocked waiting for tile slot quad_wide_66_363 (space=SB, bytes=458752, tag=Some("offset=148992 bytes=3584 bufs=1 align_bytes=32_arena_95")) in I-364
(cores stuck: [0]; every core's waits and its program are in check.log)
1 failed
~~~

## Why

In the changed order of src/schedule.py, prep.constants stands after swinl.begin, where src/swinl/qkv.py:8 first writes v, and before swinl.attention. The plan now keeps quad_wide from start to s_attn, so place in src/common/arena.py gives it bytes apart from v, an s_attn tile. The try with s_norm bears this out: Tile's scheduler deadlocked at the build, with quad_wide's memset (src/fnetl/prep.py:16) waiting on bytes held by live v, and k_ps waiting for bank 7, held by vec_ps. The runs do not isolate the other stage ranges, the earlier opens, the gates or the scalar queue for bias 0.

In these runs the build failed with quad_wide, allocated between v's first write and attention, on v's bytes, and the check passed with it kept off those bytes.

Read before the verdict: src/schedule.py:1-80, src/common/arena.py:1-60, src/common/stages.py:1-10, src/fnetl/prep.py:1-50, src/fnetl/plan.py:1-53, src/common/exchange.py:1-35.
